# Will this change to a Trainium2 kernel pass its check?

The kernel runs 3 model parts in a row (lintf, moonenc, read2) on the 8 cores of one Trainium2 chip. It is written with Tile and Bass and kept as a source tree under src/, which a build step joins into one file. The check builds it, runs it in the instruction-level simulator with the race detector on, and compares the outputs with a reference. The source before the change passes.

## The change

~~~diff
--- a/src/lintf/finish.py
+++ b/src/lintf/finish.py
@@ -1,4 +1,3 @@
-from src.common import warm
 from src.common.arena import PSUM
 from src.common.core import Alu, counts, touch, whole
 from src.common.products import product, row_of_ones
@@ -19,12 +18,11 @@
     done = {}
     with k.tc.tile_critical(name="lintf_finish", done=done):
         touch(k.nc.vector, t.y0[0])
-        warm.inline(k, 2, 8)
         total(k, t, 0, 0, BANK).then_inc(k.mm, 1)
         k.nc.tensor.nop().then_inc(k.pace, 1)
         k.nc.vector.wait_ge(k.mm, 1)
         add(k, t, 0, 0, BANK).then_inc(k.mm_d, 1)
         counts(done, (k.mm, 1))
-        done[(k.mm_d, 1)] = [t.y0[0], t.part[0], t.res, k.const.ones, k.const.b_mdown, k.const.ident, k.banks[BANK], k.banks[2]]
+        done[(k.mm_d, 1)] = [t.y0[0], t.part[0], t.res, k.const.ones, k.const.b_mdown, k.const.ident, k.banks[BANK]]
         whole(done)
 
--- a/src/read2/plan.py
+++ b/src/read2/plan.py
@@ -36,8 +36,8 @@
         ("tiny", "moon", 36192, (128, 4), F32),
         ("ms", "moon", 36224, (128, 1), F32),
         ("rstd", "moon", 36256, (128, 1), F32),
-        *((f"oA{g}", "moon", 41600 + 2304 * g, (128, 2, 576), BF) for g in range(4)),
-        ("stA", "moon", 50816, (128, 8, 2), F32),
+        *((f"oA{g}", "live", (2560, 4864, 17952, 20256)[g], (128, 2, 576), BF) for g in range(4)),
+        ("stA", "live", 7168, (128, 8, 2), F32),
         ("res", "mail", 0, (128, 576), BF),
     ])
     t.oA = [getattr(t, f"oA{g}") for g in range(4)]
--- a/src/read2/table.py
+++ b/src/read2/table.py
@@ -3,24 +3,24 @@
 def flip(k, t, q, b, base):
     if b >= 4:
         k.nc.tensor.wait_ge((k.flip_a, k.flip_d)[b % 2], b // 2 - 1)
-    bank = k.half(base + b % 4)
+    bank = k.banks[base + b % 4]
     for kk in range(4):
-        put = k.nc.tensor.transpose(bank[:, 128 * kk:128 * kk + 128], t.tab[q][:, b, 128 * kk:128 * kk + 128], k.const.ident[:])
+        put = k.nc.tensor.matmul(bank[:, 128 * kk:128 * kk + 128], t.tab[q][:, b, 128 * kk:128 * kk + 128], k.const.ident[:], start=True, stop=True)
     put.then_inc(k.flip, 1)
 def keep(k, t, q, b, base):
     engine, event = ((k.nc.scalar, k.flip_a), (k.nc.vector, k.flip_d))[b % 2]
     engine.wait_ge(k.flip, b + 1)
-    src = k.half(base + b % 4)[:, :512].rearrange("p (k v) -> p k v", k=4)
+    src = k.banks[base + b % 4].rearrange("p (k v) -> p k v", k=4)
     (engine.tensor_copy if b % 2 else engine.copy)(t.wide[q][:, :, 128 * b:128 * b + 128], src).then_inc(event, 1)
 def last(k, t, q, base):
-    nc, bank = k.nc, k.half(base)
+    nc, bank = k.nc, k.banks[base]
     nc.tensor.wait_ge(k.flip_a, 3)
     for b in range(4):
         for g in range(2):
-            put = nc.tensor.transpose(bank[64 * g:64 * g + 64, 128 * b:128 * b + 128], t.tab[q][:, 4 * g + b, 512:], k.const.ident[:])
+            put = nc.tensor.matmul(bank[64 * g:64 * g + 64, 128 * b:128 * b + 128], t.tab[q][:, 4 * g + b, 512:], k.const.ident[:], start=True, stop=True)
     put.then_inc(k.flip, 1)
     nc.scalar.wait_ge(k.flip, 9)
-    nc.scalar.copy(t.last[q][:], bank[:, :512]).then_inc(k.flip_a, 1)
+    nc.scalar.copy(t.last[q][:], bank[:]).then_inc(k.flip_a, 1)
 def run(k, t, q):
     done, b, base = {}, k.banks, PSUM["table"][0]
     with k.tc.tile_critical(name=f"table{q}", done=done):
--- a/src/schedule.py
+++ b/src/schedule.py
@@ -43,22 +43,22 @@
     moonenc.attend_and_share(k, mt, 0, 4)
     table.run(k, rt, 4)
     moonenc.finish(k, mt, 0, 0, lintf.rest(k, lt, 3, 4, 2))
-    n = weights.run("load_table0", n, moonenc_plan.qkvo_loads(mt, ins, 1) + tables[:1] + tables[5:], pace=5)
+    n = weights.run("load_table0", n, moonenc_plan.qkvo_loads(mt, ins, 1) + tables[:1] + tables[5:] + read2_plan.mlp_loads(rt, ins), pace=5)
     moonenc.enter_and_share(k, mt, 1, mt.x, lintf.rest(k, lt, 7, 5, 1))
     table.run(k, rt, 0)
     moonenc.attend_and_share(k, mt, 1, 4, lambda: lintf.share_rest(k, lt))
+    read2.clear(k, rt)
     table.run(k, rt, 5)
-    n = weights.run("load_read", n, dn1 + read2_plan.mlp_loads(rt, ins) + tables[1:2], pace=7)
+    n = weights.run("load_table1", n, dn1 + tables[1:2], pace=7)
     moonenc.finish(k, mt, 1, 0, read2.fold(k, rt))
     read2.enter_and_share(k, rt, mt.x)
-    lintf.total(k, lt)
-    y0 = lintf.keep_rows(k, lt)
-    read2.clear(k, rt)
     moonenc.round_rows(k, mt)
     read2.gate_and_share(k, rt)
     table.run(k, rt, 1)
     read2.sum_and_share(k, rt)
+    lintf.total(k, lt)
+    y0 = lintf.keep_rows(k, lt)
     halves = [(y0[:, 512 * c:512 * c + 512], outs[0][:, 512 * c:512 * c + 512]) for c in range(2)]
-    read2.read_and_share(k, rt, halves, (mt.y1[:], outs[1]), 7)
+    read2.read_and_share(k, rt, halves, (mt.y1[:], outs[1]), 3)
     read2.finish(k, rt, outs[2], 30)
 
~~~

## Review

The diff moves the oA tiles and stA from the pool named moon to the pool named live in src/read2/plan.py, so new offsets share bytes with other tiles. This look opens that file: what are the pools, what other tiles sit at these offsets in live, and what do mlp_loads write?

~~~text
$ cat -n src/read2/plan.py | sed -n '1,75p'
1	from src.common.core import BF, F32
2	from src.read2.config import GROUP, GROUPS, PAIRS
3	def place(k):
4	    t = k.arena.place_all("read", [
5	        *((f"tab{q}", "table", 9216 * q, (128, 8, 576), BF) for q in range(PAIRS)),
6	        *((f"wide{q}", "flip", 9216 * q, (128, 4, 1024), BF) for q in range(PAIRS)),
7	        *((f"last{q}", "flip", 9216 * q + 8192, (128, 512), BF) for q in range(PAIRS)),
8	        ("P", "moon", 0, (128, 3, 512), BF),
9	        ("PT", "moon", 3072, (128, 3, 4, 128), BF),
10	        ("acc", "moon", 6144, (128, 576), F32),
11	        ("o", "mail", 0, (128, 576), BF),
12	        ("st", "mail", 1152, (128, 2), F32),
13	        ("diag", "moon", 9600, (128, 8, 128), BF),
14	        ("w_gu", "moon", 16640, (128, 5, 2, 192), BF),
15	        ("w_dn", "moon", 20480, (96, 2, 640), BF),
16	        ("x2", "moon", 23040, (16, 640), BF),
17	        ("sg", "moon", 24320, (128, 192), F32),
18	        ("hid", "moon", 25088, (128, 192), BF),
19	        ("hidT", "moon", 25472, (96, 2, 128), BF),
20	        ("xT", "mail", 1664, (128, 5, 16), BF),
21	        ("xA", "mail", 1856, (128, 8, 5, 16), BF),
22	        ("xK", "moon", 27424, (128, 5, 128), BF),
23	        ("sq", "moon", 28704, (128, 5, 128), BF),
24	        ("yT", "mail", 0, (128, 8, 5, 16), BF),
25	        ("yA", "moon", 31264, (128, 8, 5, 16), BF),
26	        ("z", "moon", 32544, (128, 5, 16), F32),
27	        ("zT", "mail", 1664, (128, 5, 16), BF),
28	        ("hA", "mail", 1856, (128, 8, 5, 16), BF),
29	        ("hf", "moon", 34304, (128, 6, 128), BF),
30	        ("mx", "moon", 35840, (128, GROUPS), F32),
31	        ("sums", "moon", 35904, (128, GROUPS), F32),
32	        ("neg", "moon", 35968, (128, 4), F32),
33	        ("alpha", "moon", 36000, (128, 4), F32),
34	        ("wt", "moon", 36128, (128, 8), F32),
35	        ("all", "moon", 36160, (128, 8), F32),
36	        ("tiny", "moon", 36192, (128, 4), F32),
37	        ("ms", "moon", 36224, (128, 1), F32),
38	        ("rstd", "moon", 36256, (128, 1), F32),
39	        *((f"oA{g}", "moon", 41600 + 2304 * g, (128, 2, 576), BF) for g in range(4)),
40	        ("stA", "moon", 50816, (128, 8, 2), F32),
41	        ("res", "mail", 0, (128, 576), BF),
42	    ])
43	    t.oA = [getattr(t, f"oA{g}") for g in range(4)]
44	    for name in ("tab", "wide", "last"):
45	        setattr(t, name, [getattr(t, f"{name}{q}") for q in range(PAIRS)])
46	    return t
47	def mlp_loads(t, ins):
48	    out = []
49	    for j, n in enumerate(("w_gate", "w_up")):
50	        src = ins["read2_" + n]
51	        out.append((t.w_gu, t.w_gu[:, :4, j, :], src[:512].rearrange("(k p) n -> p k n", p=128)))
52	        out.append((t.w_gu, t.w_gu[:64, 4, j, :], src[512:]))
53	    src = ins["read2_w_down"].rearrange("(k p) n -> p k n", p=96)
54	    return out + [(t.w_dn, t.w_dn[:, :, :576], src), (t.w_dn, t.w_dn[:, :, 576:], src[:, :, 512:])]
55	def table_loads(t, ins):
56	    rows = 2 * GROUP
57	    return [(t.tab[q], t.tab[q][:], ins["read2_table"][rows * q:rows * q + rows].rearrange("(p b) n -> p b n", p=128)) for q in range(PAIRS)]
~~~

Lines 5 to 41 give the pools and, in the old source, oA at moon 41600 and w_gu at moon 16640; the other tenants of live are not in that file. From the pool name live in the diff: which plans place tiles in live, and at which offsets, and how are the pools themselves sized?

~~~text
$ grep -rnE '"live"|"moon", [0-9]|arena\.place|"moon"' src
src/common/arena.py:7:    "moon": (9792, 66560),
src/common/arena.py:10:    "live": (186944, 25888),
src/common/constants.py:14:    return k.arena.place_all("const", [
src/common/own.py:5:    return k.arena.place("own", "flip", 45056, (128, TILES * (OWN + PART)), BF)
src/common/norms.py:3:    return k.arena.place_all("norm", [
src/moonenc/plan.py:4:    rows = [(f"w_{n}{l}", "moon", 3328 * j, (KP, 4, 416), BF) for j, n in enumerate("qkv") for l in range(2)]
src/moonenc/plan.py:5:    rows += [(f"w_o{l}", "moon", 9984, (52, 8, 416), BF) for l in range(2)]
src/moonenc/plan.py:9:            (f"w_up{l}", "moon", at, (KP + 1, 4, 1664), BF),
src/moonenc/plan.py:10:            (f"w_dn{l}", "moon", at + 13312, (128, 13, 416), BF),
src/moonenc/plan.py:11:            (f"b_dn{l}", "moon", at + 24128, (1, 416), BF),
src/moonenc/plan.py:13:    return k.arena.place_all("moon", rows + [
src/moonenc/plan.py:14:        ("pT", "live", 0, (128, 4608), BF),
src/moonenc/plan.py:15:        ("turn", "live", 0, (96, 4, 8, 16, 2), F32),
src/moonenc/plan.py:16:        ("out", "live", 4096, (52, 8, 3, 96), BF),
src/moonenc/plan.py:17:        ("vB", "live", 4608, (52, 768), BF),
src/moonenc/plan.py:18:        ("gT", "live", 0, (128, 13, 96), BF),
src/moonenc/plan.py:19:        ("got", "live", 17952, (128, 8, 3, 96), BF),
src/moonenc/plan.py:23:        ("mix", "live", 9216, (128, 6, 52), BF),
src/moonenc/plan.py:24:        ("mixT", "live", 9856, (52, 8, 96), BF),
src/moonenc/plan.py:25:        ("hd_k", "live", 9216, (96, 8, 52), BF),
src/moonenc/plan.py:26:        ("hd_q", "live", 10048, (96, 8, 52), BF),
src/moonenc/plan.py:27:        ("mixA", "live", 11392, (52, 8, 96), BF),
src/moonenc/plan.py:28:        ("h", "live", 12928, (96, 416), BF),
src/moonenc/plan.py:29:        ("hT", "live", 24896, (128, 4, 96), BF),
src/moonenc/plan.py:30:        ("x", "live", 22848, (96, 416), F32),
src/moonenc/plan.py:31:        ("nm", "live", 24512, (128, 6), BF),
src/moonenc/plan.py:32:        ("inv", "live", 24544, (128, 6), F32),
src/moonenc/plan.py:33:        ("tab", "live", 24576, (96, 2, 16, 2), F32),
src/moonenc/plan.py:34:        ("raw", "live", 22848, (128, 6, 2, 16), BF),
src/moonenc/plan.py:35:        ("y1", "live", 12928, (96, 416), BF),
src/read2/plan.py:4:    t = k.arena.place_all("read", [
src/read2/plan.py:8:        ("P", "moon", 0, (128, 3, 512), BF),
src/read2/plan.py:9:        ("PT", "moon", 3072, (128, 3, 4, 128), BF),
src/read2/plan.py:10:        ("acc", "moon", 6144, (128, 576), F32),
src/read2/plan.py:13:        ("diag", "moon", 9600, (128, 8, 128), BF),
src/read2/plan.py:14:        ("w_gu", "moon", 16640, (128, 5, 2, 192), BF),
src/read2/plan.py:15:        ("w_dn", "moon", 20480, (96, 2, 640), BF),
src/read2/plan.py:16:        ("x2", "moon", 23040, (16, 640), BF),
src/read2/plan.py:17:        ("sg", "moon", 24320, (128, 192), F32),
src/read2/plan.py:18:        ("hid", "moon", 25088, (128, 192), BF),
(67 lines in all)
~~~

The moonenc plan puts pT, turn, out, vB, gT and got in live, where oA0 (2560), oA1 (4864), stA (7168), oA2 (17952) and oA3 (20256) now go; gT is 13*96*2 = 2496 bytes and ends below 2560. The list was cut at 40 lines, so lintf did not show. The lintf calls moved in the diff: which tiles does src/lintf place, and where?

~~~text
$ grep -rnE '^ +\*?\(+f?"|place_all|PSUM\[|k\.banks|keep_rows|def |warm' src/lintf
src/lintf/norm1.py:5:ROWS = PSUM["lintf.rows"]
src/lintf/norm1.py:6:def flip(k, t, i):
src/lintf/norm1.py:9:    flips.flip(k, PSUM["lintf.flip"][i % 2], [t.x[i][:, n::KT] for n in range(KT)], 128).then_inc(k.flip, 1)
src/lintf/norm1.py:10:def evacuate(k, t, i):
src/lintf/norm1.py:12:    src = k.half(PSUM["lintf.flip"][i % 2]).rearrange("p (n t) -> p n t", n=KT)
src/lintf/norm1.py:14:def stats(k, t, i):
src/lintf/norm1.py:18:def parts(k, t, i):
src/lintf/norm1.py:31:def turn(k, t, i):
src/lintf/norm1.py:35:def keep(k, t, i):
src/lintf/mix.py:5:BANKS = PSUM["lintf.mix"]
src/lintf/mix.py:8:def weigh(k, t, i):
src/lintf/mix.py:21:        put = product(k, k.banks[BANKS[g]][:, at:at + 65], steps)
src/lintf/mix.py:24:def divide(k, t, g):
src/lintf/mix.py:26:    ps = k.banks[BANKS[g]][:, :130 * count].rearrange("p (i h e) -> p i h e", i=count, h=2)
src/lintf/mix.py:33:def flip(k, t, g):
src/lintf/mix.py:39:def keep(k, t, g):
src/lintf/layer.py:7:def attend_and_share(k, t):
src/lintf/layer.py:12:def fold_up(k, t):
src/lintf/layer.py:18:def project_and_share(k, t):
src/lintf/layer.py:25:def expand_and_share(k, t, idle):
src/lintf/layer.py:29:def send_tiles(k, cc, part, tiles):
src/lintf/layer.py:34:def finish(k, t):
src/lintf/layer.py:36:def rest(k, t, first, count, idle, x=None):
src/lintf/layer.py:38:def share_rest(k, t):
src/lintf/layer.py:41:def total(k, t):
src/lintf/layer.py:43:def keep_rows(k, t):
src/lintf/mlp.py:2:from src.common import warm
src/lintf/mlp.py:6:def up(k, t, n, turn):
src/lintf/mlp.py:8:    out = k.banks[PSUM["lintf.up"][n]][:, :384].rearrange("p (r t) -> p r t", r=4)
src/lintf/mlp.py:14:def gelu(k, t, n):
src/lintf/mlp.py:17:    src = k.banks[PSUM["lintf.up"][n]][:, :384].rearrange("p (r i a) -> p r i a", r=4, i=TILES)
src/lintf/mlp.py:20:def down(k, t, i):
src/lintf/mlp.py:25:    product(k, k.banks[PSUM["lintf.down"][i % 4]][:, :FIRST], steps).then_inc(k.pv, 1)
src/lintf/mlp.py:26:def keep(k, t, i):
src/lintf/mlp.py:30:    copy(t.yp[i][:], k.banks[PSUM["lintf.down"][i % 4]][:, :FIRST]).then_inc(event, 1)
src/lintf/mlp.py:31:def run(k, t, idle):
src/lintf/mlp.py:32:    done, b = {}, k.banks
src/lintf/mlp.py:36:        warm.inline(k, PSUM["lintf.up"][7], idle)
src/lintf/plan.py:2:def place(k):
src/lintf/plan.py:3:    t = k.arena.place_all("lintf", [
(167 lines in all)
~~~

The grep showed that src/lintf/plan.py places lintf tiles from line 2 on, but its list of tiles was cut off. This look from that line: at what offsets and in which pools do y0, part and res lie, the tiles that lintf.total and keep_rows touch and that the diff moves later?

~~~text
$ cat -n src/lintf/plan.py | sed -n '1,60p'
1	from src.common.core import BF, F32
2	def place(k):
3	    t = k.arena.place_all("lintf", [
4	        *((f"x{i}", "table", 2048 * i, (128, 1024), BF) for i in range(6)),
5	        ("xT", "table", 12288, (128, 8, 768), BF),
6	        *((f"w_{n}", "table", 24576 + 2048 * j, (128, 8, 128), BF) for j, n in enumerate("qkv")),
7	        ("high", "table", 30720, (6, 384), BF),
8	        ("pairs", "table", 31488, (6, 384), BF),
9	        ("rows", "table", 32256, (6, 6, 128), BF),
10	        ("six", "table", 33792, (128, 6, 6), BF),
11	        ("b6", "table", 33888, (128, 8, 6), BF),
12	        ("sel", "table", 34016, (128, 12), BF), ("low", "table", 34048, (6, 1), F32), ("one", "table", 34080, (128, 1), F32),
13	        ("e", "table", 39936, (128, 3, 256), F32),
14	        ("w_g", "table", 43008, (128, 8, 3, 128), BF),
15	        ("qk", "table", 33792 + 320, (128, 3, 384), BF),
16	        ("g_row", "table", 36864, (1, 1024), BF), ("b_row", "table", 50688, (1, 1024), BF), ("b_qkv", "table", 52736, (1, 384), BF),
17	        ("state", "table", 53504, (128, 2, 65), BF),
18	        ("g_cols", "const", 1440, (128, 8), F32),
19	        ("w_o", "flip", 0, (128, 8, 1024), BF),
20	        ("w_up", "flip", 16384, (128, 8, 512), BF),
21	        ("b_up", "flip", 54272, (128, 4), F32),
22	        ("w_dn", "moon", 54912, (128, 4, 1024), BF),
23	        *((f"h2A{c}", "flip", 32768 + 6144 * c, (128, 8, 4, 96), BF) for c in range(2)),
24	        ("hidT", "flip", 9216, (128, 4, 6, 128), BF),
25	        ("part0", "flip", 0, (96, 8, 416), BF), ("part1", "moon", 0, (96, 8, 608), BF),
26	        ("sT", "live", 0, (128, 6, 2, 256), BF),
27	        ("qkT", "live", 6144, (128, 3, 768), BF),
28	        *((f"yp{i}", "live", 2048 * i, (128, 416), BF) for i in range(6)),
29	        *((f"yq{i}", "table", 9216 + 1216 * i, (128, 608), BF) for i in range(6)),
30	        ("va", "flip", 51200, (128, 6, 2, 65), BF),
31	        ("mix", "live", 13856, (128, 6, 128), BF),
32	        ("mixT", "mail", 0, (128, 8, 6, 16), BF),
33	        ("mixA", "mail", 1856, (128, 8, 96), BF),
34	        ("res", "live", 13856, (96, 1024), F32),
35	        *((f"h2T{c}", "mail", 768 * c, (128, 4, 96), BF) for c in range(2)),
36	        ("h2", "live", 19616, (96, 1024), BF),
37	        ("y0_0", "mail", 0, (96, 416), BF), ("y0_1", "moon", 9984, (96, 608), BF),
38	    ])
39	    t.x = [getattr(t, f"x{i}") for i in range(6)]
40	    t.w = [t.w_q, t.w_k, t.w_v]
41	    t.y0 = [t.y0_0, t.y0_1]
42	    t.h2A, t.h2T = [t.h2A0, t.h2A1], [t.h2T0, t.h2T1]
43	    t.yp, t.yq = ([getattr(t, f"{name}{i}") for i in range(6)] for name in ("yp", "yq"))
44	    t.part = [t.part0, t.part1]
45	    return t
46	def first_loads(t, ins):
47	    rows = [(t.g_row, t.g_row[:], ins["lintf_g_a"].rearrange("(o n) -> o n", o=1)), (t.b_row, t.b_row[:], ins["lintf_b_a"].rearrange("(o n) -> o n", o=1))]
48	    x = [(t.x[i], t.x[i][:], ins["lintf_x"][128 * i:128 * i + 128, :]) for i in range(6)]
49	    w = [(t.w[j], t.w[j][:], ins["lintf_w_" + n].rearrange("(p k) n -> p k n", p=128)) for j, n in enumerate("qkv")]
50	    own = [(t.b_qkv, t.b_qkv[:, 128 * j:128 * j + 128], ins["lintf_b_" + n].rearrange("(o n) -> o n", o=1)) for j, n in enumerate("qkv")]
51	    return [*rows, *w, *x[:2], *own, *x[2:]]
52	FIRST_QUEUES = (0, 1, 0, 1, 0, 1) + 8 * (0,)
53	def later_loads(t, ins):
54	    loads = []
55	    for w, n, order, parts in ((t.w_o, "w_o", "(k p)", 4), (t.w_up, "w_mup", "(p k)", 2), (t.w_dn, "w_mdown", "(k p)", 2)):
56	        src = ins["lintf_" + n].rearrange(f"{order} n -> p k n", p=128)
57	        step = src.shape[1] // parts
58	        loads += [(w, w[:, c * step:(c + 1) * step, :], src[:, c * step:(c + 1) * step, :]) for c in range(parts)]
59	    return loads[:6], loads[6:]
~~~

The same grep showed total at line 41 and keep_rows at line 43 of src/lintf/layer.py, both of which the diff moves after sum_and_share. This look: which tiles do they read and write, and through what queue or collective do the parts of the other cores arrive?

~~~text
$ cat -n src/lintf/layer.py | sed -n '1,60p'
1	from src.common import exchange
2	from src.common.core import BF, whole
3	from src.lintf import attend, fold, mlp, outproj
4	from src.lintf import finish as last
5	from src.lintf import rest as other
6	from src.lintf.config import FIRST, WIDTH
7	def attend_and_share(k, t):
8	    attend.run(k, t)
9	    with exchange.open_(k, 1, t.mixA) as cc:
10	        gain = exchange.scatter(cc, 0, t.mixA[:], t.mixT[:].rearrange("p s i a -> p s (i a)"), "R p S t -> S p R t")
11	        exchange.arrived(cc, 0, gain, t.mixA)
12	def fold_up(k, t):
13	    done = {}
14	    with k.tc.tile_critical(name="lintf_fold", done=done):
15	        fold.up(k, t)
16	        fold.up_uses(k, t, done)
17	        whole(done)
18	def project_and_share(k, t):
19	    with exchange.open_(k, 3, *t.h2A) as cc:
20	        outproj.run(k, t)
21	        gains = [exchange.gather(cc, c, t.h2A[c][:], t.h2T[c][:], "R p k t -> S p R k t", sent=2) for c in range(2)]
22	        for c in range(2):
23	            exchange.arrived(cc, c, gains[c], t.h2A[c])
24	        exchange.left(k, cc, 2, 2, *t.h2T)
25	def expand_and_share(k, t, idle):
26	    with exchange.open_(k, 7, t.part[0]) as cc:
27	        mlp.run(k, t, idle)
28	        send_tiles(k, cc, t.part[0], t.yp)
29	def send_tiles(k, cc, part, tiles):
30	    gains = [exchange.scatter(cc, i, part[16 * i:16 * i + 16], rows[:], "R (S a) n -> S a R n", sent=6) for i, rows in enumerate(tiles)]
31	    for i in range(6):
32	        exchange.arrived(cc, i, gains[i], part)
33	    exchange.left(k, cc, 6, len(tiles), *tiles)
34	def finish(k, t):
35	    last.first(k, t)
36	def rest(k, t, first, count, idle, x=None):
37	    return other.Groups(k, t, first, count, idle, x)
38	def share_rest(k, t):
39	    with exchange.open_(k, 7, t.part[1]) as cc:
40	        send_tiles(k, cc, t.part[1], t.yq)
41	def total(k, t):
42	    other.total(k, t)
43	def keep_rows(k, t):
44	    rows = k.nc.dram_tensor("y0_mine", [96, 1024], BF)
45	    for y0, cols in zip(t.y0, (slice(0, FIRST), slice(FIRST, WIDTH))):
46	        k.nc.sync.dma_start(out=rows[:, cols], in_=y0[:])
47	    return rows
~~~

Lines 34 to 37 of src/lintf/plan.py put y0_0 at mail 0 (416*2 = 832 bytes) and y0_1 at moon 9984; keep_rows reads both by nc.sync, and read2 puts yT at mail 0 and diag at moon 9600. One hazard: yT or diag now may precede that read. From the diff's import of src.common.arena: how does the arena order tiles that share bytes?

~~~text
$ cat -n src/common/arena.py | sed -n '1,75p'
1	from concourse import mybir
2	BF, F32 = mybir.dt.bfloat16, mybir.dt.float32
3	SIZE = {BF: 2, F32: 4}
4	REGIONS = {
5	    "const": (0, 6400),
6	    "mail": (6400, 3392),
7	    "moon": (9792, 66560),
8	    "table": (76352, 55296),
9	    "flip": (131648, 55296),
10	    "live": (186944, 25888),
11	}
12	TOTAL = 212832
13	BANKS, PAIRED = 8, 4
14	PSUM = {
15	    "lintf.flip": (0, 1),
16	    "lintf.sums": (5, 6, 7, 5),
17	    "lintf.qkv": (2, 3), "lintf.heads": 5,
18	    "lintf.rows": 4,
19	    "lintf.scores": 6, "lintf.state": 7,
20	    "lintf.mix": (0, 1, 0),
21	    "lintf.project": (2, 3), "lintf.norm2": (0, 1),
22	    "lintf.up": (0, 1, 2, 3, 4, 5, 6, 7), "lintf.down": (0, 1, 2, 3),
23	    "lintf.finish": 0, "lintf.rest": (1, 6),
24	    "moon.angles": 5, "moon.norm": (7, 5), "moon.k_q": (0, 2), "moon.v": (4, 5), "moon.heads": (3, 6),
25	    "moon.scores": (0, 1),
26	    "moon.rows": 4, "moon.by_token": 7, "moon.weights": (5, 6),
27	    "moon.mix": (7, 0, 2),
28	    "moon.project": 0, "moon.up": (1, 2, 3), "moon.down": 4,
29	    "read.enter": 0, "read.gate": 0, "read.roots": (1, 5), "read.hid": 2, "read.down": (3, 4),
30	    "read.logits": (0, 1, 2, 3), "read.flip": (4, 5), "read.out": (6, 7), "read.merge": (0, 4),
31	    "table": (0, 1, 2, 3),
32	    "idle": 4,
33	}
34	class Arena:
35	    def __init__(self, nc):
36	        self.nc, self.base, self.placed = nc, -(-nc.sbuf_base // 32) * 32, {}
37	        self.slab = nc.sbuf_tensor("slab", [128, TOTAL // 4], F32)
38	        self.slab.__enter__()
39	    def close(self):
40	        self.slab.__exit__(None, None, None)
41	    def place(self, name, region, at, shape, dtype):
42	        first, size = REGIONS[region]
43	        need = SIZE[dtype]
44	        for n in shape[1:]:
45	            need *= n
46	        assert at % 32 == 0 and at + need <= size, f"{name}: {at} + {need} bytes in {region} ({size})"
47	        assert name not in self.placed, name
48	        self.placed[name] = self.nc.alloc_sbuf_tensor_at(name, list(shape), dtype, offset=self.base + first + at)
49	        return self.placed[name]
50	    def place_all(self, prefix, rows):
51	        out = type(prefix, (), {})()
52	        for name, region, at, shape, dtype in rows:
53	            setattr(out, name, self.place(f"{prefix}_{name}", region, at, shape, dtype))
54	        return out
~~~

The plan lines gave y0_0 at mail 0 and y0_1 at moon 9984 but not the writers of yT. From the call gate_and_share in the diff and yT in src/read2/plan.py, this opens src/read2/gate.py, a name likely from that call: which engine writes yT and zT, and what reads or sends them?

~~~text
$ cat -n src/read2/gate.py | sed -n '1,75p'
1	from src.common.arena import PSUM
2	from src.common import constants, flips, warm
3	from src.common.core import Act, Alu, counts, touch, whole
4	from src.common.products import product
5	from src.read2 import roots
6	from src.read2.config import HID, KT, rows_of
7	class Fold:
8	    def __init__(self, k, t):
9	        self.k, self.t = k, t
10	    def fill(self):
11	        warm.inline(self.k, PSUM["idle"], 13)
12	    def after(self):
13	        k, t, gain = self.k, self.t, constants.column(self.k, "read2_g_m")
14	        for kk in range(KT):
15	            n, w = rows_of(kk), t.w_gu[:, kk].rearrange("p j n -> p (j n)")
16	            put = k.nc.vector.tensor_scalar(w[:n], w[:n], gain[:n, kk:kk + 1], None, op0=Alu.mult)
17	        put.then_inc(k.e3, 1)
18	    def end(self, done):
19	        done[(self.k.e3, 1)] = [self.t.w_gu, self.k.const.cols]
20	def hidden(k, t):
21	    nc, ps = k.nc, k.banks[PSUM["read.gate"]]
22	    roots.squares(k, t, t.xA[:])
23	    nc.vector.tensor_copy(t.xK[:].rearrange("p k (r a) -> p k r a", r=8), t.xA[:].rearrange("p r k a -> p k r a")).then_inc(k.e0, 1)
24	    nc.tensor.wait_ge(k.e0, 1)
25	    for kk in range(KT):
26	        if kk == 2:
27	            roots.run(k, t, PSUM["read.roots"][0])
28	        n = rows_of(kk)
29	        put = nc.tensor.matmul(ps[:, :2 * HID], t.xK[:n, kk, :], t.w_gu[:n, kk].rearrange("p j n -> p (j n)"), start=kk == 0, stop=kk == KT - 1)
30	    put.then_inc(k.mm, 1)
31	    nc.scalar.wait_ge(k.rsq, 1)
32	    nc.scalar.wait_ge(k.mm, 1)
33	    nc.scalar.activation(t.sg[:], ps[:, :HID], Act.Silu, scale=t.rstd[:]).then_inc(k.mm_a, 1)
34	    nc.vector.wait_ge(k.mm_a, 1)
35	    nc.vector.scalar_tensor_tensor(t.hid[:], ps[:, HID:2 * HID], t.rstd[:], t.sg[:], op0=Alu.mult, op1=Alu.mult).then_inc(k.mm_d, 1)
36	def turn(k, t):
37	    nc = k.nc
38	    nc.tensor.wait_ge(k.mm_d, 1)
39	    flips.flip(k, PSUM["read.hid"], [t.hid[:, 96 * m:96 * m + 96] for m in range(2)], 128).then_inc(k.flip, 1)
40	    nc.scalar.wait_ge(k.flip, 1)
41	    flips.copy_out(nc.scalar, t.hidT[:].rearrange("p m t -> p (m t)"), k.half(PSUM["read.hid"])[:96, :256]).then_inc(k.flip_a, 1)
42	def down(k, t):
43	    nc = k.nc
44	    nc.tensor.wait_ge(k.flip_a, 1)
45	    for kk in range(KT):
46	        out = k.banks[PSUM["read.down"][kk // 4]][:, 128 * (kk % 4):128 * (kk % 4) + 128]
47	        put = product(k, out, [(t.w_dn[:, m, 128 * kk:128 * kk + 128], t.hidT[:, m, :]) for m in range(2)])
48	        if kk >= 3:
49	            put.then_inc(k.pv, 1)
50	    for engine, event, first, count in ((nc.vector, k.pv_d, 0, 4), (nc.scalar, k.pv_a, 4, 1)):
51	        engine.wait_ge(k.pv, 1 + first // 4)
52	        src = k.banks[PSUM["read.down"][first // 4]][:, :128 * count].rearrange("p (k s a) -> p k s a", k=count, s=8)
53	        dst = t.yT[:, :, first:first + count, :].rearrange("p s k a -> p k s a")
54	        flips.copy_out(engine, dst, src).then_inc(event, 1)
55	    nc.scalar.preload_act_table(Act.Exp)
56	def run(k, t):
57	    done, b = {}, k.banks
58	    with k.tc.tile_critical(name="read_gate", done=done):
59	        touch(k.nc.vector, t.xK, t.hid, t.ms, t.yT)
60	        touch(k.nc.scalar, t.sq, t.sg, t.hidT, t.yT)
61	        touch(k.nc.gpsimd, t.rstd)
62	        hidden(k, t)
63	        turn(k, t)
64	        down(k, t)
65	        more = roots.finish(k, t, done, PSUM["read.roots"][0])
66	        counts(done, (k.e0, 1), (k.mm, 1), (k.mm_a, 1), (k.mm_d, 1), (k.flip, 1), (k.flip_a, 1), (k.pv, 2))
67	        done[(k.pv_a, 1)] = [t.yT, b[4]]
68	        done[(k.pv_d, 1)] = [t.yT, t.xA, t.xK, t.w_gu, t.sg, t.hid, t.hidT, k.const.ident, b[0], b[2], b[3], *more]
69	        done[(k.pv, 2)] += [t.w_dn]
70	        whole(done)
~~~

The arena orders nothing: lines 41 to 49 only place tensors at fixed offsets. Gate lines 50 to 54 write yT on vector and scalar, at mail 0, where y0_0 lies. From the schedule hunk: where does lintf.finish, the name of the diff's other hunk, stand against keep_rows, gate_and_share and clear, and what lies between them?

~~~text
$ cat -n src/schedule.py | sed -n '14,66p'
14	    with tc.manual_schedule():
15	        program(k, lt, mt, rt, ins, outs)
16	    k.close()
17	def program(k, lt, mt, rt, ins, outs):
18	    weights = stream.Stream(k)
19	    tables = read2_plan.table_loads(rt, ins)
20	    n = weights.run("load_first", 0, lintf_plan.first_loads(lt, ins), queues=lintf_plan.FIRST_QUEUES)
21	    norms.prepare(k)
22	    constants.prepare(k)
23	    fold.selectors(k, lt)
24	    own.prepare(k)
25	    (early, down), small = lintf_plan.later_loads(lt, ins), constants.late_loads(k.const, ins) + moonenc_plan.angle_loads(mt, ins)
26	    n = weights.run("load_lintf", n, early + small + moonenc_plan.qkvo_loads(mt, ins, 0))
27	    lintf.attend_and_share(k, lt)
28	    constants.turn_late(k)
29	    lintf.project_and_share(k, lt)
30	    lintf.fold_up(k, lt)
31	    moonenc.heads(k, mt)
32	    moonenc.tables(k, mt)
33	    (up0, dn0), (up1, dn1) = (moonenc_plan.mlp_loads(mt, ins, l) for l in range(2))
34	    n = weights.run("load_down", n, down + tables[2:3], pace=1)
35	    n = weights.run("load_moon0", n, up0 + tables[3:4], pace=2)
36	    lintf.expand_and_share(k, lt, 8)
37	    table.run(k, rt, 2)
38	    lintf.finish(k, lt)
39	    n = weights.run("load_table3", n, dn0 + tables[4:5], pace=3)
40	    moonenc.enter_and_share(k, mt, 0, lt.y0[0], lintf.rest(k, lt, 0, 3, 4, mt.x))
41	    table.run(k, rt, 3)
42	    n = weights.run("load_moon1", n, up1, pace=4)
43	    moonenc.attend_and_share(k, mt, 0, 4)
44	    table.run(k, rt, 4)
45	    moonenc.finish(k, mt, 0, 0, lintf.rest(k, lt, 3, 4, 2))
46	    n = weights.run("load_table0", n, moonenc_plan.qkvo_loads(mt, ins, 1) + tables[:1] + tables[5:], pace=5)
47	    moonenc.enter_and_share(k, mt, 1, mt.x, lintf.rest(k, lt, 7, 5, 1))
48	    table.run(k, rt, 0)
49	    moonenc.attend_and_share(k, mt, 1, 4, lambda: lintf.share_rest(k, lt))
50	    table.run(k, rt, 5)
51	    n = weights.run("load_read", n, dn1 + read2_plan.mlp_loads(rt, ins) + tables[1:2], pace=7)
52	    moonenc.finish(k, mt, 1, 0, read2.fold(k, rt))
53	    read2.enter_and_share(k, rt, mt.x)
54	    lintf.total(k, lt)
55	    y0 = lintf.keep_rows(k, lt)
56	    read2.clear(k, rt)
57	    moonenc.round_rows(k, mt)
58	    read2.gate_and_share(k, rt)
59	    table.run(k, rt, 1)
60	    read2.sum_and_share(k, rt)
61	    halves = [(y0[:, 512 * c:512 * c + 512], outs[0][:, 512 * c:512 * c + 512]) for c in range(2)]
62	    read2.read_and_share(k, rt, halves, (mt.y1[:], outs[1]), 7)
63	    read2.finish(k, rt, outs[2], 30)
~~~

The arena lines showed fixed placement and gate lines 50 to 54 showed vector and scalar writing yT at mail 0. From the diff's moved calls total and clear: which lines of src touch y0, diag, oA and stA, that is, who writes y0_0 and y0_1 and what does clear fill?

~~~text
$ grep -rnE 't\.y0|t\.diag|t\.oA|t\.stA|def clear|memset|\by0\[|def touch|def whole' src
src/schedule.py:40:    moonenc.enter_and_share(k, mt, 0, lt.y0[0], lintf.rest(k, lt, 0, 3, 4, mt.x))
src/schedule.py:61:    halves = [(y0[:, 512 * c:512 * c + 512], outs[0][:, 512 * c:512 * c + 512]) for c in range(2)]
src/common/core.py:33:def whole(done):
src/common/core.py:37:def touch(engine, *tensors):
src/common/constants.py:64:    nc.gpsimd.memset(t.ident[:], 0.0)
src/common/constants.py:65:    make_identity(nc, t.ident[:], nomemset=True)
src/common/constants.py:66:    nc.gpsimd.memset(t.late[:], 0.0)
src/common/constants.py:67:    nc.gpsimd.memset(t.ones[:], 1.0)
src/common/constants.py:68:    nc.gpsimd.memset(t.mask[:], 1.0)
src/common/own.py:8:    pool.memset(k.own[:], 0.0)
src/common/norms.py:11:    k.nc.vector.memset(k.norm.power[:], -0.5)
src/moonenc/prepare.py:13:        nc.gpsimd.memset(t.hT[96:, 3, :], 1.0).then_inc(k.e0, 1)
src/moonenc/prepare.py:16:            nc.gpsimd.memset(t.got[rows, :, 0, :], 0.0).then_inc(k.e0, 1)
src/moonenc/prepare.py:24:        nc.gpsimd.memset(t.V[:, :, HEAD:HEAD + 1], 1.0).then_inc(k.e0, 1)
src/moonenc/prepare.py:27:            nc.gpsimd.memset(rows[32:64, :], 0.0).then_inc(k.e0, 1)
src/moonenc/prepare.py:29:            nc.gpsimd.memset(rows[64:, :], 0.0).then_inc(k.e0, 1)
src/moonenc/prepare.py:31:        nc.gpsimd.memset(t.kB[MAX_ROW:MAX_ROW + 1, :], 1.0).then_inc(k.e0, 1)
src/read2/layer.py:6:def clear(k, t):
src/read2/layer.py:25:    with exchange.open_(k, 5 + len(t.oA), t.stA, *t.oA, slot, room) as cc:
src/read2/layer.py:28:        exchange.to_first(k, cc, ((4,), (t.stA,), t.st), (range(5, 5 + len(t.oA)), t.oA, t.o))
src/read2/merge.py:6:def clear(k, t):
src/read2/merge.py:9:        for one in t.oA:
src/read2/merge.py:10:            k.nc.gpsimd.memset(one[:], 0.0)
src/read2/merge.py:11:        k.nc.gpsimd.memset(t.hf[:, KT - 1:, :], 0.0)
src/read2/merge.py:12:        k.nc.gpsimd.memset(t.stA[:], 1.0).then_inc(k.e0, 1)
src/read2/merge.py:13:        done[(k.e0, 1)] = [*t.oA, t.stA, t.hf]
src/read2/merge.py:17:    softmax.lowest(k, t.tiny[:, 0:1], t.stA[:, :, 0]).then_inc(k.e0, 1)
src/read2/merge.py:19:    softmax.weights(k, t.wt[:], t.stA[:, :, 0], 1.0, t.tiny[:, 0:1]).then_inc(k.e1, 1)
src/read2/merge.py:21:    nc.vector.tensor_tensor(t.all[:], t.wt[:], t.stA[:, :, 1], op=Alu.mult)
src/read2/merge.py:31:        flips.gain_out(nc.vector, t.diag[:, r, :], k.const.ident[:], t.all[:, r:r + 1]).then_inc(k.e2, 1)
src/read2/merge.py:32:        flips.gain_out(nc.scalar, t.diag[:, r + 1, :], k.const.ident[:], t.all[:, r + 1:r + 2]).then_inc(k.mm_a, 1)
src/read2/merge.py:36:        touch(nc.vector, t.tiny, t.wt, t.all, t.diag, t.res)
src/read2/merge.py:37:        touch(nc.scalar, t.wt, t.diag, t.res)
src/read2/merge.py:43:                put = nc.tensor.matmul(b[bank][:, :last - first], t.diag[:, r, :], t.oA[r // 2][:, r % 2, first:last], start=r == 0, stop=r == 7)
src/read2/merge.py:50:        done[(k.mm_a, 5)] = [t.res, *t.oA, t.stA, t.tiny, t.wt, t.all, t.diag, k.const.ident, b[2], b[BANKS[0]], b[BANKS[1]]]
src/read2/plan.py:43:    t.oA = [getattr(t, f"oA{g}") for g in range(4)]
src/lintf/layer.py:45:    for y0, cols in zip(t.y0, (slice(0, FIRST), slice(FIRST, WIDTH))):
src/lintf/layer.py:46:        k.nc.sync.dma_start(out=rows[:, cols], in_=y0[:])
src/lintf/plan.py:41:    t.y0 = [t.y0_0, t.y0_1]
src/lintf/rest.py:24:            self.k.nc.scalar.copy(self.x[:], self.t.y0[0][:]).then_inc(self.k.e1, 1)
(51 lines in all)
~~~

Schedule lines 54 to 58 show keep_rows before gate_and_share today and lintf.finish at line 38; the grep lists src/read2/merge.py 9 to 12 as the memsets of clear, in oA, hf and stA. From rest.py and its total, which lintf/layer.py line 42 calls: is y0_0 written again in total, or is y0_1 alone?

~~~text
$ grep -rnE 'total|y0|add\(|part|res|def |done\[|touch|BANK' src/lintf/rest.py
3:from src.common.core import counts, touch, whole
7:BANKS = PSUM["lintf.rest"]
9:    def __init__(self, k, t, first, count, idle, x=None):
11:    def fill(self):
15:            bank, cols = k.banks[BANKS[m % 2]][:, :HALF], slice(FIRST + HALF * h, FIRST + HALF * h + HALF)
22:    def after(self):
24:            self.k.nc.scalar.copy(self.x[:], self.t.y0[0][:]).then_inc(self.k.e1, 1)
25:    def end(self, done):
29:        done[(k.e3, self.count)] = [t.hidT, t.w_dn, *(t.yq[i] for i in sorted(tiles)), *(k.banks[b] for b in BANKS)]
31:            done[(k.e1, 1)] = [self.x, t.y0[0]]
32:def total(k, t):
34:    with k.tc.tile_critical(name="lintf_rest", done=done):
35:        touch(k.nc.vector, t.y0[1])
37:            finish.total(k, t, 1, h, BANKS[h]).then_inc(k.mm, 1)
39:            finish.add(k, t, 1, h, BANKS[h]).then_inc(k.mm_d, 1)
41:        done[(k.mm_d, 2)] = [t.y0[1], t.part[1], t.res, k.const.ones, k.const.b_mdown, k.const.ident, *(k.banks[b] for b in BANKS)]
~~~

Clear, in src/read2/merge.py lines 9 to 12, fills hf (tile at moon 34304) from index KT - 1 on, as well as oA and stA, and the diff puts it before the second moonenc.finish. From src/moonenc/plan.py, printed by the grep on moon: at which offsets do the layer 1 weights w_up1, w_dn1 and b_dn1 lie, and do they or w_gu share bytes with hf?

~~~text
$ cat -n src/moonenc/plan.py | sed -n '1,40p'
1	from src.common.core import BF, F32
2	from src.moonenc.config import KP
3	def place(k):
4	    rows = [(f"w_{n}{l}", "moon", 3328 * j, (KP, 4, 416), BF) for j, n in enumerate("qkv") for l in range(2)]
5	    rows += [(f"w_o{l}", "moon", 9984, (52, 8, 416), BF) for l in range(2)]
6	    for l in range(2):
7	        at = 16640 + 24960 * l
8	        rows += [
9	            (f"w_up{l}", "moon", at, (KP + 1, 4, 1664), BF),
10	            (f"w_dn{l}", "moon", at + 13312, (128, 13, 416), BF),
11	            (f"b_dn{l}", "moon", at + 24128, (1, 416), BF),
12	        ]
13	    return k.arena.place_all("moon", rows + [
14	        ("pT", "live", 0, (128, 4608), BF),
15	        ("turn", "live", 0, (96, 4, 8, 16, 2), F32),
16	        ("out", "live", 4096, (52, 8, 3, 96), BF),
17	        ("vB", "live", 4608, (52, 768), BF),
18	        ("gT", "live", 0, (128, 13, 96), BF),
19	        ("got", "live", 17952, (128, 8, 3, 96), BF),
20	        ("kB", "flip", 51200, (128, 768), BF),
21	        ("qB", "flip", 52736, (128, 768), BF),
22	        ("V", "flip", 54304, (128, 6, 53), BF),
23	        ("mix", "live", 9216, (128, 6, 52), BF),
24	        ("mixT", "live", 9856, (52, 8, 96), BF),
25	        ("hd_k", "live", 9216, (96, 8, 52), BF),
26	        ("hd_q", "live", 10048, (96, 8, 52), BF),
27	        ("mixA", "live", 11392, (52, 8, 96), BF),
28	        ("h", "live", 12928, (96, 416), BF),
29	        ("hT", "live", 24896, (128, 4, 96), BF),
30	        ("x", "live", 22848, (96, 416), F32),
31	        ("nm", "live", 24512, (128, 6), BF),
32	        ("inv", "live", 24544, (128, 6), F32),
33	        ("tab", "live", 24576, (96, 2, 16, 2), F32),
34	        ("raw", "live", 22848, (128, 6, 2, 16), BF),
35	        ("y1", "live", 12928, (96, 416), BF),
36	    ])
37	def weight(t, name, l):
38	    return getattr(t, f"{name}{l}")
39	def qkvo_loads(t, ins, l):
40	    out = []
~~~

Total touches y0[1] alone in the lines printed, so total does not rewrite y0_0 there; w_up1, w_dn1 and b_dn1 lie from 16640+24960 = 41600 on, above hf's end at 34304+1536 = 35840 and w_gu's end at 20480. Open from arena line 48: does the library, for tensors set at an offset, treat a read after another tensor's write as stale, as a race, or silently?

~~~text
$ grep -rnE '[Uu]ninit|[Ss]tale|another tensor|other tensor|overwritten|[Oo]verlapping (tile|tensor|alloc|mem)|clobber' lib/concourse
(library or docs, not printed)
~~~

The last grep did not show how the simulator judges a read of bytes now held by another tensor. The overwrite of y0_0 by yT rests on printed lines; the class bad read is likely. What does the check report?

## Verdict

1. The change moves oA and stA to live, clear and mlp_loads earlier, and lintf.total with keep_rows after sum_and_share.
2. New bytes: oA0, oA1 and stA span live 2560 to 7232; oA2 and oA3 span 17952 to 22560. They miss gT (13*96*2 = 2496), y1 (12928), res (13856 + 4096 = 17952) and x (22848). They share bytes with pT, turn, out, vB and got, among others; the last readers of those tiles were not read, so that hazard stays open.
3. The early w_gu (moon 16640) and hf (end 34304 + 1536 = 35840) lie below w_up1, w_dn1 and b_dn1, which lie from 16640 + 24960 = 41600 on, and below w_gu lie layer 1's w_q1, w_k1, w_v1 and w_o1, which end at 9984 + 8*416*2 = 16640. The last reader of layer 0's weights was not read, so the order against it stays open.
4. The PSUM change from k.half to k.banks, and the warm-up removals, stay open: neither helper was read.
5. The heaviest risk is y0_0, at mail 0, 416*2 = 832 bytes (src/lintf/plan.py 37). keep_rows reads it by nc.sync (src/lintf/layer.py 45 to 46). read2's yT is also at mail 0 (src/read2/plan.py 24), written by vector and scalar (src/read2/gate.py 50 to 54). Before, keep_rows stood ahead of gate_and_share. Now it follows. src/lintf/rest.py total touches y0[1], so it likely does not restore y0_0. The arena places at fixed offsets and moves nothing. The DMA therefore reads bytes that are now another tensor's; the simulator likely reports a bad read.

Forecast: bad read.

## The check

~~~text
tile_stack_lintf_moonenc_read2.py: 48 modules, 2030 lines
E   concourse.bass_interp.WorkerFailure: Worker process crashed during simulation: 1 (exit code 1), 2 (exit code 1), 3 (exit code 1), 4 (exit code 1), 5 (exit code 1), 6 (exit code 1), 7 (exit code 1), 8 (exit code 1)
E   Worker 1 raised RuntimeError: Attempt to read data for sbuf tensor timed_kernel/lintf_y0_0_166 (id: 79) accessed memory that's potentially conflicting with
E     - timed_kernel/read_yT_238 (debug: Some(OpDebugInfo(OpDebugInfoData { op_name: None, tensorizer_id: None, filename: Some("tile_stack_lintf_moonenc_read2.py"), lineno: Some(51), bass_funcname: Some("common_arena__Arena.place"), kernel_name: Some("test_tile_stack_lintf_moonenc_read2:timed_kernel"), 
E    [len(self.mem_ids) = 171]
E   caused by RuntimeError: in instruction I-3145: OpDebugInfo(OpDebugInfoData { op_name: None, tensorizer_id: None, filename: Some("tile_stack_lintf_moonenc_read2.py"), lineno: Some(970), bass_funcname: Some("lintf_layer__keep_rows"), kernel_name: Some("test_tile_stack_lintf_moonenc_read2:timed_kernel"), 
E   (The other workers' errors are in this exception's `raised`, and on stderr.)
1 failed
~~~

## Finding the cause

The check reports the read of y0_0 in keep_rows meeting bytes of read_yT, as the trace said. Bytes moon 29984 to 31264 lie between sq (28704 + 128*5*2 = 29984) and yA (31264) in the printed plan. From gate_and_share, sum_and_share and read_and_share in the diff: what do src/read2/layer.py's exchanges send, and which tiles stand between yT and keep_rows?

~~~text
$ cat -n src/read2/layer.py | sed -n '1,50p'
1	from src.common import exchange
2	from src.common.core import BF
3	from src.read2 import enter, gate, gather, merge, readout
4	def fold(k, t):
5	    return gate.Fold(k, t)
6	def clear(k, t):
7	    merge.clear(k, t)
8	def enter_and_share(k, t, x):
9	    with exchange.open_(k, 1, t.xA) as cc:
10	        enter.run(k, t, x)
11	        gain = exchange.gather(cc, 0, t.xA[:], t.xT[:], "R p k a -> S p R k a")
12	        exchange.arrived(cc, 0, gain, t.xA)
13	def gate_and_share(k, t):
14	    with exchange.open_(k, 1, t.yA) as cc:
15	        gate.run(k, t)
16	        gain = exchange.scatter(cc, 0, t.yA[:], t.yT[:], "R p S k a -> S p R k a")
17	        exchange.arrived(cc, 0, gain, t.yA)
18	def sum_and_share(k, t):
19	    with exchange.open_(k, 1, t.hA) as cc:
20	        gather.run(k, t)
21	        gain = exchange.gather(cc, 0, t.hA[:], t.zT[:], "R p k a -> S p R k a")
22	        exchange.arrived(cc, 0, gain, t.hA)
23	def read_and_share(k, t, halves, other, idle):
24	    slot, room = (k.nc.dram_tensor(name, [8, 96 * 512], BF) for name in ("slot", "room"))
25	    with exchange.open_(k, 5 + len(t.oA), t.stA, *t.oA, slot, room) as cc:
26	        readout.run(k, t, idle)
27	        exchange.rows_in_pieces(k, cc, 0, slot, halves, other, room)
28	        exchange.to_first(k, cc, ((4,), (t.stA,), t.st), (range(5, 5 + len(t.oA)), t.oA, t.o))
29	def finish(k, t, out, idle):
30	    merge.run(k, t, idle)
31	    k.nc.scalar.dma_start(out=out[:, :], in_=t.res[:])
~~~

The check confirms the yT and y0_0 conflict. A cure could move yT, or read y0_0 ahead of the gate. From the mail region in the printed arena: does any line of src name mail, or yT, y0_0 and the other senders there, in a way that ties a sent tile to that region?

~~~text
$ grep -rnE 'mail|\.yT|\.zT|\.y0_|REGIONS|29984|32864' src
src/common/arena.py:4:REGIONS = {
src/common/arena.py:6:    "mail": (6400, 3392),
src/common/arena.py:42:        first, size = REGIONS[region]
src/read2/layer.py:16:        gain = exchange.scatter(cc, 0, t.yA[:], t.yT[:], "R p S k a -> S p R k a")
src/read2/layer.py:21:        gain = exchange.gather(cc, 0, t.hA[:], t.zT[:], "R p k a -> S p R k a")
src/read2/gate.py:53:        dst = t.yT[:, :, first:first + count, :].rearrange("p s k a -> p k s a")
src/read2/gate.py:59:        touch(k.nc.vector, t.xK, t.hid, t.ms, t.yT)
src/read2/gate.py:60:        touch(k.nc.scalar, t.sq, t.sg, t.hidT, t.yT)
src/read2/gate.py:67:        done[(k.pv_a, 1)] = [t.yT, b[4]]
src/read2/gate.py:68:        done[(k.pv_d, 1)] = [t.yT, t.xA, t.xK, t.w_gu, t.sg, t.hid, t.hidT, k.const.ident, b[0], b[2], b[3], *more]
src/read2/plan.py:11:        ("o", "mail", 0, (128, 576), BF),
src/read2/plan.py:12:        ("st", "mail", 1152, (128, 2), F32),
src/read2/plan.py:20:        ("xT", "mail", 1664, (128, 5, 16), BF),
src/read2/plan.py:21:        ("xA", "mail", 1856, (128, 8, 5, 16), BF),
src/read2/plan.py:24:        ("yT", "mail", 0, (128, 8, 5, 16), BF),
src/read2/plan.py:27:        ("zT", "mail", 1664, (128, 5, 16), BF),
src/read2/plan.py:28:        ("hA", "mail", 1856, (128, 8, 5, 16), BF),
src/read2/plan.py:41:        ("res", "mail", 0, (128, 576), BF),
src/read2/gather.py:5:        touch(nc.vector, t.z, t.zT)
src/read2/gather.py:8:        nc.vector.tensor_tensor(t.zT[:], t.z[:], t.xT[:], op=Alu.add).then_inc(k.e0, 1)
src/read2/gather.py:9:        done[(k.e0, 1)] = [t.yA, t.xT, t.z, t.zT]
src/lintf/plan.py:32:        ("mixT", "mail", 0, (128, 8, 6, 16), BF),
src/lintf/plan.py:33:        ("mixA", "mail", 1856, (128, 8, 96), BF),
src/lintf/plan.py:35:        *((f"h2T{c}", "mail", 768 * c, (128, 4, 96), BF) for c in range(2)),
src/lintf/plan.py:37:        ("y0_0", "mail", 0, (96, 416), BF), ("y0_1", "moon", 9984, (96, 608), BF),
src/lintf/plan.py:41:    t.y0 = [t.y0_0, t.y0_1]
~~~

The check names read_yT against lintf_y0_0. From the exchange module imported at line 1 of src/lintf/layer.py: how does an exchange guard the tile it sends, so that a yT in another region or a y0_0 read beside it would still be ordered?

~~~text
$ cat -n src/common/exchange.py | sed -n '1,75p'
1	from concourse import mybir
2	from concourse.replica_groups import get_cc_xor_peer_info
3	CORES = [list(range(8))]
4	BITS = mybir.dt.uint16
5	def open_(k, sems, *buffers):
6	    return k.tc.collective(replica_groups=CORES, shared_outs=[b[:] for b in buffers], sems=sems)
7	def gather(cc, n, into, source, pattern, sent=None):
8	    return cc.remote_dma_broadcast_einops(into, source, remote_sem=cc.sems[n], repeat=pattern, local_sem=cc.sems[sent] if sent else None)
9	def scatter(cc, n, into, source, pattern, sent=None):
10	    return cc.remote_dma_broadcast_einops(into, source, remote_sem=cc.sems[n], rearrange=pattern, local_sem=cc.sems[sent] if sent else None)
11	def to_first(k, cc, *sends):
12	    peers = {}
13	    for arm in k.tc.SwitchCoreId([mybir.EngineType.Pool]):
14	        rank = arm.logical % 8
15	        for r in range(8):
16	            peers[r] = get_cc_xor_peer_info(arm.logical - rank + r, r, node_id_4=arm.node_id_4)
17	        mine = peers[rank]
18	        for sems, buffers, source in sends:
19	            group = 8 // len(buffers)
20	            cc.remote_dma(buffers[rank // group][:, rank % group].bitcast(BITS), source[:].bitcast(BITS), remote_sem=cc.sems[sems[rank // group]],
21	                          pid=mine.peer_pid, routing_id=mine.peer_routing_id, dma_engine_mask=mine.peer_dma_mask)
22	        if rank == 0:
23	            for sems, buffers, _ in sends:
24	                group = 8 // len(buffers)
25	                for g, (n, buffer) in enumerate(zip(sems, buffers)):
26	                    gain = sum(peers[r].peer_dma_mask.bit_count() for r in range(group * g, group * g + group))
27	                    cc.wait_inc(cc.sems[n], gain, acquire=[buffer[:]])
28	def arrived(cc, n, gain, *buffers):
29	    cc.wait_inc(cc.sems[n], gain, acquire=[b[:] for b in buffers])
30	def left(k, cc, n, sends, *sources):
31	    cc.wait_inc(cc.sems[n], sends * k.nc.gpsimd.remote_dma_broadcast_local_sem_inc, acquire_for_writing=[s[:] for s in sources],
32	                block_collective=True)
33	def release(cc, n, *buffers):
34	    return cc.remote_sem_update_broadcast(cc.sems[n], release=[b[:] for b in buffers]).ins.remote_sem_inc()
35	def credited(cc, n, gain):
36	    cc.wait_inc(cc.sems[n], gain, block_collective=True)
37	def rows_in_pieces(k, cc, first, slot, pieces, other, room):
38	    views = [view(slot, source) for source, _ in pieces]
39	    arrived(cc, first, gather(cc, first, views[0], pieces[0][0], "R p n -> S R p n"), slot)
40	    beside = view(room, other[0])
41	    arrived(cc, first + 1, gather(cc, first + 1, beside, other[0], "R p n -> S R p n"), room)
42	    store_rows(k, views[0], pieces[0][1])
43	    credit = release(cc, first + 2, slot)
44	    store_rows(k, beside, other[1])
45	    credited(cc, first + 2, credit)
46	    arrived(cc, first + 3, gather(cc, first + 3, views[1], pieces[1][0], "R p n -> S R p n"), slot)
47	    store_rows(k, views[1], pieces[1][1])
48	def view(slot, source):
49	    rows, width = source.shape
50	    return slot.rearrange("r n -> (r n)")[:8 * rows * width].rearrange("(r p n) -> r p n", r=8, p=rows)
51	def store_rows(k, every, out):
52	    rows = out.rearrange("(i r a) n -> i r a n", i=6, r=8)
53	    for i in range(6):
54	        k.nc.sync.dma_start(out=rows[i], in_=every[:, 16 * i:16 * i + 16, :])
~~~

Merge, readout and gather write no yT in the printed lists. From oA and stA, now on live 2560 to 7232 and 17952 to 22560: in which moonenc files are pT, out, vB and got still used after attend_and_share?

~~~text
$ grep -rnE 't\.(pT|out|vB|got|gT|turn)\b' src/moonenc
src/moonenc/tail.py:9:        touch(k.nc.scalar, t.hT, t.gT)
src/moonenc/tail.py:18:            t.x, t.h, t.hT, t.mixA, t.gT, *(weight(t, n, l) for n in ("w_up", "w_dn", "b_dn")), c.ident, c.late_f, c.ones, *b[:6], b[7], *more,
src/moonenc/layer.py:9:    with exchange.open_(k, 1, t.got) as cc:
src/moonenc/layer.py:11:        gain = exchange.scatter(cc, 0, t.got[:HEAD], t.out[:], "R e S n t -> S e R n t")
src/moonenc/layer.py:12:        exchange.arrived(cc, 0, gain, t.got)
src/moonenc/weigh.py:11:        put = k.nc.tensor.transpose(k.half(V_BANK)[:, HEAD * j:HEAD * j + HEAD], t.vB[:, 128 * j:128 * j + 128], k.const.ident[:HEAD, :HEAD])
src/moonenc/weigh.py:29:    softmax.weights(k, t.pT[:, 512 * n:512 * n + 512], k.banks[UNITS[n % 2]][:], SCALE).then_inc(k.exp, 1)
src/moonenc/weigh.py:35:    steps = [(t.pT[:, 128 * (TILES * i + j):128 * (TILES * i + j) + 128], t.V[:, j, :]) for j in range(TILES)]
src/moonenc/mlp.py:17:    k.nc.scalar.activation(t.gT[:, first:last, :].rearrange("p m t -> p (m t)"), k.banks[PSUM["moon.up"][g]][:, :OWN * (last - first)],
src/moonenc/mlp.py:33:            put = nc.tensor.matmul(out, t.gT[:, m, :], w[:, m, :], start=False, stop=m == 12)
src/moonenc/enter.py:23:    k.nc.scalar.copy(t.out[:, 4 * g:4 * g + 4, 2, :], src).then_inc(k.val_a, 1)
src/moonenc/enter.py:27:    by = [t.turn[:, 2 * n + j].rearrange("p h d e -> p h (d e)") for j in range(2)]
src/moonenc/enter.py:34:    cos, sin = t.turn[:, 2 * n], t.turn[:, 2 * n + 1]
src/moonenc/enter.py:51:    flips.copy_out(engine, t.out[:, :, n, :], src).then_inc(event, 1)
src/moonenc/enter.py:55:        touch(k.nc.vector, t.h, t.hT, t.turn, t.hd_k, t.out)
src/moonenc/enter.py:56:        touch(k.nc.scalar, t.hT, t.hd_k, t.out)
src/moonenc/enter.py:76:        done[(k.val_a, 2)] = [t.out, b[3], b[5], b[7]]
src/moonenc/enter.py:78:            t.out, rows, t.h, t.hd_k, t.hd_q, t.hT, t.tab, t.turn, weight(t, "w_k", l), weight(t, "w_q", l), weight(t, "w_v", l), c.ident, c.late_f, *b, *more,
src/moonenc/scores.py:6:    k.nc.vector.tensor_copy(t.qB[:HEAD].rearrange("p (r t) -> p r t", r=8), t.got[:HEAD, :, 1, :]).then_inc(k.e0, 1)
src/moonenc/scores.py:8:    for dst, n in ((t.kB, 0), (t.vB, 2)):
src/moonenc/scores.py:9:        k.nc.gpsimd.tensor_copy(dst[:HEAD].rearrange("p (r t) -> p r t", r=8), t.got[:HEAD, :, n, :]).then_inc(k.e1, 1)
src/moonenc/scores.py:17:        put = k.nc.tensor.matmul(out, t.qB[:, 128 * i:128 * i + 128], t.got[:, 4 * c:4 * c + 4, 0, :], start=True, stop=True)
src/moonenc/prepare.py:16:            nc.gpsimd.memset(t.got[rows, :, 0, :], 0.0).then_inc(k.e0, 1)
src/moonenc/prepare.py:19:        done[(k.e0, 3)] = [t.hT, t.got]
src/moonenc/attend.py:8:        touch(k.nc.scalar, t.V, t.pT, t.mixT)
src/moonenc/attend.py:9:        touch(k.nc.gpsimd, t.kB, t.vB)
src/moonenc/attend.py:46:    done[(k.flip_a, 4)] = [t.mixT, t.got, t.qB, t.kB, t.vB, t.nm, t.mix, t.inv, t.V, t.pT, k.const.ident, *k.banks]
~~~

The exchange lines give yT's send no local semaphore. For the move of yT to moon 29984, from the printed uses of yT: which lines in src/read2 touch sq, xK, yA, z and hf, its neighbours, and in what files?

~~~text
$ grep -rnE 't\.(sq|xK|yA|z|hf|yT)\b' src/read2
src/read2/layer.py:14:    with exchange.open_(k, 1, t.yA) as cc:
src/read2/layer.py:16:        gain = exchange.scatter(cc, 0, t.yA[:], t.yT[:], "R p S k a -> S p R k a")
src/read2/layer.py:17:        exchange.arrived(cc, 0, gain, t.yA)
src/read2/readout.py:11:    nc.vector.tensor_copy(t.xK[:].rearrange("p k (r a) -> p k r a", r=8), t.hA[:].rearrange("p r k a -> p k r a")).then_inc(k.e3, 1)
src/read2/readout.py:14:        nc.vector.tensor_scalar(t.hf[:, kk, :], t.xK[:, kk, :], gain[:, kk:kk + 1], None, op0=Alu.mult).then_inc(k.e3, 1)
src/read2/readout.py:17:        put = nc.vector.tensor_scalar(t.hf[rows, 4 + g, :], t.xK[rows, 4, :], gain[rows, 4:5], None, op0=Alu.mult)
src/read2/readout.py:27:        k.nc.tensor.matmul(out, t.hf[:, kk, :], t.wide[q][:, kk, GROUP * g:GROUP * g + GROUP], start=kk == 0, stop=False)
src/read2/readout.py:30:    k.nc.tensor.matmul(out, t.hf[:, 4 + g, :], t.last[q][:], start=False, stop=True).then_inc(k.score, 1)
src/read2/readout.py:101:        touch(k.nc.vector, t.xK, t.hf, t.mx, t.neg, t.PT, t.acc, t.o)
src/read2/readout.py:102:        touch(k.nc.scalar, t.sq, t.P, t.sums, t.alpha)
src/read2/readout.py:154:        t.o, t.hA, t.xK, t.hf, *t.wide, *t.last, *t.tab, t.mx, t.neg, t.P, t.PT, t.sums, t.alpha, t.acc, t.tiny, k.const.cols, k.const.ident, *b, *more,
src/read2/roots.py:5:    dst = t.sq[:].rearrange("p k (r a) -> p r k a", r=8)
src/read2/roots.py:10:    steps = [(t.sq[:rows_of(kk), kk, :], k.const.ones[:rows_of(kk), 0:1]) for kk in range(KT)]
src/read2/roots.py:18:    return [t.sq, t.ms, t.rstd, k.norm.power, k.const.ones, k.banks[bank]]
src/read2/merge.py:11:        k.nc.gpsimd.memset(t.hf[:, KT - 1:, :], 0.0)
src/read2/merge.py:13:        done[(k.e0, 1)] = [*t.oA, t.stA, t.hf]
src/read2/gate.py:23:    nc.vector.tensor_copy(t.xK[:].rearrange("p k (r a) -> p k r a", r=8), t.xA[:].rearrange("p r k a -> p k r a")).then_inc(k.e0, 1)
src/read2/gate.py:29:        put = nc.tensor.matmul(ps[:, :2 * HID], t.xK[:n, kk, :], t.w_gu[:n, kk].rearrange("p j n -> p (j n)"), start=kk == 0, stop=kk == KT - 1)
src/read2/gate.py:53:        dst = t.yT[:, :, first:first + count, :].rearrange("p s k a -> p k s a")
src/read2/gate.py:59:        touch(k.nc.vector, t.xK, t.hid, t.ms, t.yT)
src/read2/gate.py:60:        touch(k.nc.scalar, t.sq, t.sg, t.hidT, t.yT)
src/read2/gate.py:67:        done[(k.pv_a, 1)] = [t.yT, b[4]]
src/read2/gate.py:68:        done[(k.pv_d, 1)] = [t.yT, t.xA, t.xK, t.w_gu, t.sg, t.hid, t.hidT, k.const.ident, b[0], b[2], b[3], *more]
src/read2/gather.py:5:        touch(nc.vector, t.z, t.zT)
src/read2/gather.py:6:        nc.vector.tensor_reduce(t.z[:], t.yA[:].rearrange("p r k a -> p k a r"), axis=AX.X, op=Alu.add)
src/read2/gather.py:8:        nc.vector.tensor_tensor(t.zT[:], t.z[:], t.xT[:], op=Alu.add).then_inc(k.e0, 1)
src/read2/gather.py:9:        done[(k.e0, 1)] = [t.yA, t.xT, t.z, t.zT]
~~~

The moonenc lines put got, vB and pT in the attend release at src/moonenc/attend.py line 46; the uses listed in tail.py and mlp.py name gT but not those tiles. The read2 list shows no reader of yT outside gate and layer.py line 16. Does a yT between sq and yA let keep_rows read y0_0 intact after sum_and_share?

The message names a read of lintf_y0_0 in lintf_layer keep_rows that meets bytes last written through read_yT. src/lintf/plan.py line 37 puts y0_0 at mail 0 with 416*2 = 832 bytes, and src/read2/plan.py line 24 puts yT at mail 0 with 8*5*16*2 = 1280 bytes. The change's schedule hunk moves keep_rows from before gate_and_share to after sum_and_share, so gate lines 50 to 54 write yT first, and the nc.sync read of layer.py line 46 then finds yT's bytes. The cure gives yT the gap from moon 29984, where sq ends (28704 + 5*128*2), to 31264, where yA begins: exactly 1280 bytes. Mail 0 then keeps y0_0 through the gate.

~~~diff
--- a/src/read2/plan.py
+++ b/src/read2/plan.py
@@ -21,7 +21,7 @@
         ("xA", "mail", 1856, (128, 8, 5, 16), BF),
         ("xK", "moon", 27424, (128, 5, 128), BF),
         ("sq", "moon", 28704, (128, 5, 128), BF),
-        ("yT", "mail", 0, (128, 8, 5, 16), BF),
+        ("yT", "moon", 29984, (128, 8, 5, 16), BF),
         ("yA", "moon", 31264, (128, 8, 5, 16), BF),
         ("z", "moon", 32544, (128, 5, 16), F32),
         ("zT", "mail", 1664, (128, 5, 16), BF),
~~~

The check will likely pass: yT no longer shares bytes with y0_0, while total and keep_rows stay after sum_and_share as the change intends. The order of the earlier clear and of the early w_gu load against their old tenants is the part least covered by printed lines.

~~~text
tile_stack_lintf_moonenc_read2.py: 48 modules, 2030 lines
Relative error of output 0 in the simulator: 2.978e-03
Relative error of output 1 in the simulator: 3.473e-03
Relative error of output 2 in the simulator: 1.051e-02
1 passed
~~~

## Why

src/lintf/plan.py puts y0_0 at mail 0 with 832 bytes, and src/read2/plan.py put yT at mail 0 with 1280 bytes. The change moved keep_rows, which reads y0_0 through nc.sync, from before gate_and_share to after sum_and_share, so in the schedule it follows the vector and scalar writes of yT in src/read2/gate.py. The check failed in keep_rows on reading lintf_y0_0 and named read_yT as potentially conflicting. Moving yT alone to moon 29984, with keep_rows left late, made the check pass, which isolates the shared bytes; no run put keep_rows back alone. In these versions, y0_0 and yT sharing mail 0 held with keep_rows ahead of gate_and_share and failed with it after sum_and_share, where separate bytes held.

Read before the verdict: src/read2/plan.py:1-75, src/lintf/plan.py:1-60, src/lintf/layer.py:1-60, src/common/arena.py:1-75, src/read2/gate.py:1-75, src/schedule.py:14-66, src/moonenc/plan.py:1-40.
